# Will this change to a Trainium2 kernel pass its check?

The kernel runs 3 model parts in a row (unet, mamba780, pythia1b) on the 8 cores of one Trainium2 chip. It is written with Tile and Bass and kept as a source tree under src/, which a build step joins into one file. The check builds it, runs it in the instruction-level simulator with the race detector on, and compares the outputs with a reference. The source before the change passes.

## The change

~~~diff
--- a/src/common/exchange.py
+++ b/src/common/exchange.py
@@ -1,18 +1,19 @@
 from contextlib import contextmanager
 from src.common.types import GROUP
 LOCAL = 3
+SHORT = 2
 @contextmanager
-def opened(k, outs, pieces):
-    with k.tc.collective(replica_groups=GROUP, shared_outs=outs, sems=pieces + LOCAL) as cc:
+def opened(k, outs, pieces, stream=None):
+    with k.tc.collective(replica_groups=GROUP, shared_outs=outs, sems=pieces + (LOCAL if pieces > SHORT else 0), stream=stream) as cc:
         yield cc
 def exchange(k, cc, moves, form):
-    left, incs = k.nc.gpsimd.remote_dma_broadcast_local_sem_inc, []
+    left, incs, paced = k.nc.gpsimd.remote_dma_broadcast_local_sem_inc, [], len(moves) > SHORT
     for n, (out, in_, pattern, sizes) in enumerate(moves):
-        mine = cc.sems[n % LOCAL - LOCAL]
-        if n >= LOCAL:
+        mine = cc.sems[n % LOCAL - LOCAL] if paced else None
+        if paced and n >= LOCAL:
             cc.wait_inc(mine, left, acquire_for_writing=[moves[n - LOCAL][1]], block_collective=True)
         incs.append(cc.remote_dma_broadcast_einops(out, in_, remote_sem=cc.sems[n], sizes=sizes, local_sem=mine, **{form: pattern}))
-    for n in range(max(0, len(moves) - LOCAL), len(moves)):
+    for n in range(len(moves) - LOCAL, len(moves)) if paced else ():
         cc.wait_inc(cc.sems[n % LOCAL - LOCAL], left, acquire_for_writing=[moves[n][1]], block_collective=True)
     for n, inc in enumerate(incs):
         cc.wait_inc(cc.sems[n], inc, acquire=[moves[n][0]])
--- a/src/mamba/gates.py
+++ b/src/mamba/gates.py
@@ -1,3 +1,4 @@
+from src.common.tables import ahead
 from src.common.types import FN
 from src.mamba.config import CHUNKS, ORDER, PAIRS, T
 def gate(k, n):
@@ -13,11 +14,12 @@
         nc.scalar.activation(s.gate[:, n, :], s.wtmp[:], FN.Silu).then_inc(k.act, 1)
 def grams(k):
     nc, s = k.nc, k.s
-    with k.tc.tile_critical(name="mamba_grams", done={(k.pe, 1): [s.bcall[:]], (k.act, 1): [s.gt[:], *k.whole(0)]}):
+    with k.tc.tile_critical(name="mamba_grams", done={(k.pe, 1): [s.bcall[:]], (k.act, 1): [s.gt[:], *k.whole(0)], (k.act, 2): [s.spare[:], s.mhalf[:]]}):
         for b, at, n in PAIRS:
             for q in range(4):
                 m = nc.tensor.matmul(k.bank(0, 128, n, at), lhsT=s.bcall[:, q, 128 * b : 128 * b + 128], rhs=s.bcall[:, 4 + q, T - n : T], start=q == 0, stop=q == 3)
         m.then_inc(k.pe, 1)
         nc.scalar.wait_ge(k.pe, 1)
         nc.scalar.copy(s.gt[:], k.bank(0, 128, 768)).then_inc(k.act, 1)
+        ahead(k, FN.Exp, 3).then_inc(k.act, 1)
 
--- a/src/mamba/output.py
+++ b/src/mamba/output.py
@@ -2,10 +2,12 @@
 from src.common.types import OP, X
 from src.mamba.config import EPS, OUT, TAIL
 INNER = 3072
+def send_tail(k):
+    s = k.s
+    with exchange.opened(k, [s.mg24all[:], s.ss24all[:]], 2) as cc:
+        exchange.gather(k, cc, [(s.mg24all[:], s.mg24[:].rearrange("p n t -> p (n t)"), "R p f -> S p R f", None), (s.ss24all[:], s.ss24[:], "R p f -> S (R p) f", None)])
 def tail(k):
     nc, s = k.nc, k.s
-    with exchange.opened(k, [s.mg24all[:], s.ss24all[:]], 2) as cc:
-        exchange.gather(k, cc, [(s.mg24all[:], s.mg24[:].rearrange("p n t -> p (n t)"), "R p f -> S p R f", None), (s.ss24all[:], s.ss24[:], "R p f -> S (R p) f", None)])
     done = {(k.pe, 2): [s.mg24all[:], s.ss24all[:], s.onesf[:], s.wmo[:]], (k.dve, 2): [s.y1t[:], s.r24[:], s.xres24[:], *k.whole(6, 7)], (k.pool, 1): [s.r24[:], s.mhalf[:]]}
     with k.tc.tile_critical(name="mamba_tail_out", done=done):
         for c in range(24):
--- a/src/mamba/ssd.py
+++ b/src/mamba/ssd.py
@@ -2,9 +2,9 @@
 from src.common.types import FN, OP
 from src.common.vectors import G_O
 from src.mamba.config import HEADS, PAIRS, T
-D, Y, SS = (1, 2, 4, 6, 9, 11), (3, 5, 7, 10, 12, 14), (8, 13, 15)
-E, SQ = (1, 2, 3, 5, 6, 8), (4, 7, 9)
-MM, W = (1, 2, 3, 7, 8, 12), (4, 9, 13)
+D, Y, SS = (1, 2, 4, 6, 8, 10), (3, 5, 7, 9, 12, 13), (11, 14, 15)
+E, SQ = (1, 2, 3, 4, 6, 7), (5, 8, 9)
+MM, W = (1, 2, 3, 4, 8, 9), (5, 10, 13)
 def tensor_engine(k):
     s, t = k.s, k.nc.tensor
     def d(h):
@@ -27,7 +27,7 @@
         for tt in range(3):
             m = t.matmul(k.bank(6, 128, 1, 3 * a + tt), lhsT=s.msq[:, 128 * tt : 128 * tt + 128], rhs=s.ones[:, 0:1], start=True, stop=True)
         m.then_inc(k.pe, 1)
-    d(0), d(1), y(0), d(2), y(1), d(3), y(2), ss(0), d(4), y(3), d(5), y(4), ss(1), y(5), ss(2)
+    d(0), d(1), y(0), d(2), y(1), d(3), y(2), d(4), y(3), d(5), ss(0), y(4), y(5), ss(1), ss(2)
 def scalar_engine(k):
     s, a = k.s, k.nc.scalar
     def exp(h):
@@ -40,7 +40,7 @@
         if n:
             a.wait_ge(k.pe, SS[n - 1])
         a.activation(s.msq[:], s.wtmp[:], FN.Square).then_inc(k.act, 1)
-    exp(0), exp(1), exp(2), square(0), exp(3), exp(4), square(1), exp(5), square(2)
+    exp(0), exp(1), exp(2), exp(3), square(0), exp(4), exp(5), square(1), square(2)
 def vector_engine(k):
     s, v = k.s, k.nc.vector
     def mm(h):
@@ -52,12 +52,13 @@
         v.wait_ge(k.pe, Y[2 * n + 1])
         if n:
             v.wait_ge(k.act, SQ[n - 1])
+            v.wait_ge(k.dve, W[n - 1] + 2)
         v.scalar_tensor_tensor(s.wtmp[:], s.act3[:, n, :], s.skipv[:, n : n + 1], k.bank(4 + n % 2, 128, T), OP.mult, OP.add).then_inc(k.dve, 1)
         v.wait_ge(k.dve, W[n])
         v.tensor_mul(s.wtmp[:], s.wtmp[:], s.gate[:, n, :]).then_inc(k.dve, 1)
         v.wait_ge(k.dve, W[n] + 1)
         v.tensor_scalar(getattr(s, f"mloc{n}")[:], s.wtmp[:], s.vm[:, G_O + n : G_O + n + 1], None, OP.mult).then_inc(k.dve, 1)
-    mm(0), mm(1), mm(2), tile(0), mm(3), mm(4), tile(1), mm(5), tile(2)
+    mm(0), mm(1), mm(2), mm(3), tile(0), mm(4), mm(5), tile(1), tile(2)
     v.wait_ge(k.pe, SS[2])
     v.tensor_copy(s.ssrow[:], k.bank(6, 128, 9)).then_inc(k.dve, 1)
 def mix(k, loads):
--- a/src/pythia/intake.py
+++ b/src/pythia/intake.py
@@ -4,10 +4,11 @@
 from src.common.vectors import COLS
 from src.common.warm import busy
 from src.pythia.config import B, EPS
-def receive(k):
+def receive(k, make):
     s = k.s
     dst = s.yg[:, 0:1536].rearrange("b (r f) -> b r f", r=8)
     with exchange.opened(k, [dst], 1) as cc:
+        make(k)
         exchange.gather(k, cc, [(dst, s.y1t[:], "R p f -> S p R f", None)])
 def norm(k):
     nc, s = k.nc, k.s
--- a/src/schedule.py
+++ b/src/schedule.py
@@ -34,9 +34,9 @@
     m_pr.project(k, loads.project(k))
     m_in.local_moves(k)
     m_tail.tail(k, loads.tail(k))
+    m_out.send_tail(k)
     gates.gate(k, 0)
-    m_out.tail(k)
-    p_in.receive(k)
+    p_in.receive(k, m_out.tail)
     gates.gate(k, 1)
 def pythia(k):
     p_in.norm(k)
--- a/src/unet/proj.py
+++ b/src/unet/proj.py
@@ -49,6 +49,6 @@
         exchange.gather(k, cc, exchange.channels(xf, s.y0a, s.y0b, 384))
 def send_rows(k):
     rows = k.y0d[:, 0:1280].rearrange("(a p) c -> p a c", p=128)
-    with exchange.opened(k, [rows], 1) as cc:
+    with exchange.opened(k, [rows], 1, stream="rows") as cc:
         exchange.gather(k, cc, [(rows, k.s.y0tok[:], "R p a c -> S p a (R c)", None)])
 
~~~

## Review

The change touches the exchange helper, the mamba gates, the tail, the ssd order, the pythia intake and the row send. The question: in what order does src/schedule.py issue these pieces, and which function follows which?

~~~text
$ cat -n src/schedule.py | sed -n '1,70p'
1	from src import last, loads
2	from src.common import consts, stream, vectors
3	from src.mamba import gates, intake as m_in, output as m_out, project as m_pr, ssd, steps, tail as m_tail
4	from src.pythia import cache, heads, intake as p_in, output as p_out
5	from src.unet import attention as u_at, conv, intake as u_in, proj, qkv as u_qkv
6	def run(k):
7	    with k.tc.manual_schedule():
8	        unet(k)
9	        mamba(k)
10	        pythia(k)
11	def unet(k):
12	    stream.start(k, loads.start(k), vectors.residues(k), loads.first(k))
13	    consts.first(k)
14	    consts.second(k)
15	    k.read_index()
16	    stream.vectors(k, "unet_biases", vectors.heads(k), loads.second(k))
17	    u_in.intake(k)
18	    conv.first(k, loads.conv0(k), consts.third)
19	    stream.vectors(k, "mamba_vectors", vectors.mamba(k))
20	    vectors.turn_heads(k)
21	    conv.second(k, loads.conv1(k))
22	    stream.vectors(k, "pythia_vectors", vectors.pythia(k))
23	    u_qkv.project(k, loads.qkv(k))
24	    u_at.attend(k, loads.scores(k), loads.keys(k))
25	    vectors.turn_mamba(k)
26	    steps.prepare(k)
27	    vectors.turn_pythia(k)
28	    m_in.prepare(k)
29	    proj.output(k)
30	    m_pr.taps(k)
31	    cache.turn_keys(k, 0, 6, (6, 7))
32	def mamba(k):
33	    proj.send_rows(k)
34	    m_pr.project(k, loads.project(k))
35	    m_in.local_moves(k)
36	    m_tail.tail(k, loads.tail(k))
37	    gates.gate(k, 0)
38	    m_out.tail(k)
39	    p_in.receive(k)
40	    gates.gate(k, 1)
41	def pythia(k):
42	    p_in.norm(k)
43	    gates.gate(k, 2)
44	    gates.grams(k)
45	    cache.turn_keys(k, 6, 12, (6, 7))
46	    ssd.mix(k, loads.mix(k))
47	    heads.heads(k)
48	    k.nc.sync.dma_start(out=k.o[0][:, :], in_=k.y0d[:, 0:1280])
49	    p_in.residual(k)
50	    p_out.down(k)
51	    m_out.scales(k)
52	    last.last(k)
~~~

src/schedule.py issues mamba at lines 32-40 and pythia at 41-52, with proj.send_rows at 33, m_out.tail at 38, p_in.receive at 39 and ssd.mix at 46. The ssd order is renumbered by hand in the change. The question: what are the waits, banks and increments of src/mamba/ssd.py on the tensor, scalar and vector engines before the change, so that each count can be recomputed?

~~~text
$ cat -n src/mamba/ssd.py | sed -n '1,80p'
1	from src.common import exchange, stream
2	from src.common.types import FN, OP
3	from src.common.vectors import G_O
4	from src.mamba.config import HEADS, PAIRS, T
5	D, Y, SS = (1, 2, 4, 6, 9, 11), (3, 5, 7, 10, 12, 14), (8, 13, 15)
6	E, SQ = (1, 2, 3, 5, 6, 8), (4, 7, 9)
7	MM, W = (1, 2, 3, 7, 8, 12), (4, 9, 13)
8	def tensor_engine(k):
9	    s, t = k.s, k.nc.tensor
10	    def d(h):
11	        if h >= 2:
12	            t.wait_ge(k.act, E[h - 2])
13	        for b, at, n in PAIRS:
14	            out = k.bank(2 * (h % 2), 128, n, at)
15	            t.matmul(out, lhsT=s.sel[:, h, :], rhs=s.parts[:, T - n : T], start=True, stop=False)
16	            t.matmul(out, lhsT=s.parts[:, 128 * b : 128 * b + 128], rhs=s.nsel[:, h : h + 1].broadcast_to([128, n]), start=False, stop=False)
17	            m = t.matmul(k.bank(2 * (h % 2), 128, 128, at), lhsT=s.ident[:], rhs=s.negmask[:], start=False, stop=True)
18	        m.then_inc(k.pe, 1)
19	    def y(h):
20	        t.wait_ge(k.dve, MM[h])
21	        for i, (b, at, n) in enumerate(sorted(PAIRS)):
22	            m = t.matmul(k.bank(4 + h // 2 % 2, 128, n, T - n)[64 * (h % 2) : 64 * (h % 2) + 64], lhsT=s.vdt[:, b, 64 * h : 64 * h + 64], rhs=s.mm[:, h % 2, at : at + n],
23	                         start=i == 0, stop=i == 2)
24	        m.then_inc(k.pe, 1)
25	    def ss(a):
26	        t.wait_ge(k.act, SQ[a])
27	        for tt in range(3):
28	            m = t.matmul(k.bank(6, 128, 1, 3 * a + tt), lhsT=s.msq[:, 128 * tt : 128 * tt + 128], rhs=s.ones[:, 0:1], start=True, stop=True)
29	        m.then_inc(k.pe, 1)
30	    d(0), d(1), y(0), d(2), y(1), d(3), y(2), ss(0), d(4), y(3), d(5), y(4), ss(1), y(5), ss(2)
31	def scalar_engine(k):
32	    s, a = k.s, k.nc.scalar
33	    def exp(h):
34	        a.wait_ge(k.pe, D[h])
35	        if h >= 2:
36	            a.wait_ge(k.dve, MM[h - 2])
37	        a.activation(s.dx[:, h % 2, :], k.bank(2 * (h % 2), 128, 768), FN.Exp).then_inc(k.act, 1)
38	    def square(n):
39	        a.wait_ge(k.dve, W[n] + 1)
40	        if n:
41	            a.wait_ge(k.pe, SS[n - 1])
42	        a.activation(s.msq[:], s.wtmp[:], FN.Square).then_inc(k.act, 1)
43	    exp(0), exp(1), exp(2), square(0), exp(3), exp(4), square(1), exp(5), square(2)
44	def vector_engine(k):
45	    s, v = k.s, k.nc.vector
46	    def mm(h):
47	        v.wait_ge(k.act, E[h])
48	        if h >= 2:
49	            v.wait_ge(k.pe, Y[h - 2])
50	        v.tensor_mul(s.mm[:, h % 2, :], s.dx[:, h % 2, :], s.gt[:]).then_inc(k.dve, 1)
51	    def tile(n):
52	        v.wait_ge(k.pe, Y[2 * n + 1])
53	        if n:
54	            v.wait_ge(k.act, SQ[n - 1])
55	        v.scalar_tensor_tensor(s.wtmp[:], s.act3[:, n, :], s.skipv[:, n : n + 1], k.bank(4 + n % 2, 128, T), OP.mult, OP.add).then_inc(k.dve, 1)
56	        v.wait_ge(k.dve, W[n])
57	        v.tensor_mul(s.wtmp[:], s.wtmp[:], s.gate[:, n, :]).then_inc(k.dve, 1)
58	        v.wait_ge(k.dve, W[n] + 1)
59	        v.tensor_scalar(getattr(s, f"mloc{n}")[:], s.wtmp[:], s.vm[:, G_O + n : G_O + n + 1], None, OP.mult).then_inc(k.dve, 1)
60	    mm(0), mm(1), mm(2), tile(0), mm(3), mm(4), tile(1), mm(5), tile(2)
61	    v.wait_ge(k.pe, SS[2])
62	    v.tensor_copy(s.ssrow[:], k.bank(6, 128, 9)).then_inc(k.dve, 1)
63	def mix(k, loads):
64	    s = k.s
65	    dst = [s.mgall0, s.mgall1, s.mgall2, s.ssall]
66	    src = [s.mloc0, s.mloc1, s.mloc2, s.ssrow]
67	    with exchange.opened(k, [d[:] for d in dst], 4) as cc:
68	        inner = [s.dx[:], s.mm[:], s.wtmp[:], s.msq[:]]
69	        done = {(k.pe, 15): [*inner, s.sel[:], s.nsel[:], s.parts[:], s.ident[:], s.negmask[:], s.vdt[:], s.ones[:]], (k.act, 9): [*inner, *k.whole(0, 2)],
70	                (k.dve, 16): [*inner, s.gt[:], s.act3[:], s.skipv[:], s.gate[:], s.vm[:], s.ssrow[:], *k.whole(4, 5, 6)]}
71	        for n in range(3):
72	            done[(k.dve, W[n] + 2)] = [src[n][:]]
73	        with k.tc.tile_critical(name="mamba_mix", done=done):
74	            stream.issue(k, done, loads)
75	            tensor_engine(k)
76	            scalar_engine(k)
77	            vector_engine(k)
78	        exchange.gather(k, cc, [(d[:], x[:], "R p f -> S p R f", None) for d, x in zip(dst, src)])
~~~

Lines 5-7 of src/mamba/ssd.py hold counts that the change renumbers, and lines 38-43, 51-62 wait on them; by the printed loop orders the new tuples match the new order, and the open points are wtmp, msq and bank 4. Other hazards are the sources of exchanges that lose the local wait, the rows stream order, and tail opened inside another collective. How does src/common/exchange.py use its semaphores?

~~~text
$ cat -n src/common/exchange.py | sed -n '1,40p'
1	from contextlib import contextmanager
2	from src.common.types import GROUP
3	LOCAL = 3
4	@contextmanager
5	def opened(k, outs, pieces):
6	    with k.tc.collective(replica_groups=GROUP, shared_outs=outs, sems=pieces + LOCAL) as cc:
7	        yield cc
8	def exchange(k, cc, moves, form):
9	    left, incs = k.nc.gpsimd.remote_dma_broadcast_local_sem_inc, []
10	    for n, (out, in_, pattern, sizes) in enumerate(moves):
11	        mine = cc.sems[n % LOCAL - LOCAL]
12	        if n >= LOCAL:
13	            cc.wait_inc(mine, left, acquire_for_writing=[moves[n - LOCAL][1]], block_collective=True)
14	        incs.append(cc.remote_dma_broadcast_einops(out, in_, remote_sem=cc.sems[n], sizes=sizes, local_sem=mine, **{form: pattern}))
15	    for n in range(max(0, len(moves) - LOCAL), len(moves)):
16	        cc.wait_inc(cc.sems[n % LOCAL - LOCAL], left, acquire_for_writing=[moves[n][1]], block_collective=True)
17	    for n, inc in enumerate(incs):
18	        cc.wait_inc(cc.sems[n], inc, acquire=[moves[n][0]])
19	def gather(k, cc, moves):
20	    exchange(k, cc, moves, "repeat")
21	def scatter(k, cc, moves):
22	    exchange(k, cc, moves, "rearrange")
23	def channels(pieces, a, b, cols):
24	    rows = [a[32 * r : 32 * r + 32, 0:cols] for r in range(4)] + [b[:, 0:cols]]
25	    return [(pieces[r][:, :, 0:cols], rows[r], "R (p c) f -> S (R p) c f", dict(c=2, p=16)) for r in range(5)]
~~~

src/common/exchange.py lines 11-16 give each piece a local semaphore and wait with acquire_for_writing on its source; with at most two pieces the change drops both. The question, so that the unguarded source and the stream name can be judged: in which files and lines of the library is the collective context written, with stream, shared_outs and the slots?

~~~text
$ grep -rnE 'shared_outs|collective_wait_slots|take_collective_slots|stream: str|_order_token' lib/concourse
(library or docs, not printed)
~~~

The grep pointed to lib/concourse/tile.py lines 608-841 for the collective context. The question: what do lines 596-675 say about stream and the sends whose source may still be read?

~~~text
$ cat -n lib/concourse/tile.py | sed -n '596,675p'
(library or docs, not printed)
~~~

Lines 603-667 of tile.py show that a send without its own local semaphore gets one of Tile's few completion semaphores, with tracking of its source. With no entry given, successive collectives that agree in groups, alternate_barrier_sems and stream name share a token, while one that differs from them in its stream name has another; between the two, a ring slot or kept semaphore that both take and DMA queues in common give an order. The question: which lines of src open a collective or call the exchange helpers, with how many pieces, and which lines use the names spare, mhalf, y0tok and y1t?

~~~text
$ grep -rnE 'opened\(|exchange\.(gather|scatter)|tc\.collective|remote_|s\.spare|mhalf|y0tok|y1t\b|ahead\(' src
src/mamba/intake.py:47:    k.nc.gpsimd.tensor_tensor(k.s.rt[:, 4:7], k.s.rt[:, 0:3], k.s.mhalf[:].broadcast_to([128, 3]), OP.pow).then_inc(k.pool, 1)
src/mamba/output.py:7:    with exchange.opened(k, [s.mg24all[:], s.ss24all[:]], 2) as cc:
src/mamba/output.py:8:        exchange.gather(k, cc, [(s.mg24all[:], s.mg24[:].rearrange("p n t -> p (n t)"), "R p f -> S p R f", None), (s.ss24all[:], s.ss24[:], "R p f -> S (R p) f", None)])
src/mamba/output.py:9:    done = {(k.pe, 2): [s.mg24all[:], s.ss24all[:], s.onesf[:], s.wmo[:]], (k.dve, 2): [s.y1t[:], s.r24[:], s.xres24[:], *k.whole(6, 7)], (k.pool, 1): [s.r24[:], s.mhalf[:]]}
src/mamba/output.py:18:        nc.gpsimd.tensor_tensor(s.r24[:, 1:2], s.r24[:, 0:1], s.mhalf[0:TAIL], OP.pow).then_inc(k.pool, 1)
src/mamba/output.py:20:        nc.vector.scalar_tensor_tensor(s.y1t[:], k.bank(6, TAIL, OUT), s.r24[:, 1:2], s.xres24[:], OP.mult, OP.add).then_inc(k.dve, 1)
src/mamba/output.py:23:    done = {(k.pool, 1): [s.r2[:], s.mhalf[:]], (k.dve, 2): [s.ssall[:], s.r2[:]]}
src/mamba/output.py:29:        nc.gpsimd.tensor_tensor(s.r2[:, 3:6], s.r2[:, 0:3], s.mhalf[:].broadcast_to([128, 3]), OP.pow).then_inc(k.pool, 1)
src/mamba/project.py:75:    ahead(k, FN.Softplus)
src/mamba/project.py:80:    ahead(k, FN.Silu, 1)
src/mamba/project.py:87:    ahead(k, FN.Exp, 2).then_inc(k.act, 1)
src/mamba/project.py:91:    with exchange.opened(k, [s.bcall[:]], 1) as cc:
src/mamba/project.py:93:                (k.act, 15): [s.bcl[:]], (k.act, 20): [*x, s.spare[:], s.act3[:], s.gate24[:], s.dtv[:], s.sq[:], s.rbc[:], s.dtc[:], s.mhalf[:], *k.whole(0, 2, 7)],
src/mamba/project.py:95:                (k.pool, 1): [s.rt[:], s.mhalf[:]]}
src/mamba/project.py:101:        exchange.gather(k, cc, [(s.bcall[:], s.bcl[:], "R p f -> S p R f", None)])
src/mamba/plan.py:47:    ("y1t", "act", 31488, (24, 192), BF),
src/mamba/ssd.py:67:    with exchange.opened(k, [d[:] for d in dst], 4) as cc:
src/mamba/ssd.py:78:        exchange.gather(k, cc, [(d[:], x[:], "R p f -> S p R f", None) for d, x in zip(dst, src)])
src/last.py:5:    with exchange.opened(k, [*(m_out.rows(k, tt) for tt in range(3)), p_out.gathered(k)], 4) as cc:
src/last.py:7:        exchange.gather(k, cc, moves)
src/pythia/intake.py:10:    with exchange.opened(k, [dst], 1) as cc:
src/pythia/intake.py:11:        exchange.gather(k, cc, [(dst, s.y1t[:], "R p f -> S p R f", None)])
src/pythia/intake.py:16:    done = {(k.pe, 1): [s.pn[:], s.ident[:], s.ones[:], *k.whole(6)], (k.dve, 10): [s.ha[:]], (k.dve, 14): [s.hm[:], *used, *k.whole(5)], (k.pool, 1): [s.lmv[:], s.mhalf[:]]}
src/pythia/intake.py:27:        nc.gpsimd.tensor_tensor(s.lmv[:, 3:4], s.lmv[:, 2:3], s.mhalf[0:B], OP.pow).then_inc(k.pool, 1)
src/pythia/output.py:7:    with exchange.opened(k, [s.parts8[:]], 1) as cc:
src/pythia/output.py:19:        exchange.scatter(k, cc, [(s.parts8[:], s.part[:], "R p (S f) -> S p R f", None)])
src/pythia/heads.py:89:            (k.act, 2): [s.hid[:], s.up[:], s.pex[:], s.sm[:], s.spare[:], s.mhalf[:]]}
src/pythia/heads.py:95:        ahead(k, FN.Gelu_apprx_tanh)
src/common/tables.py:1:def ahead(k, function, n=0):
src/common/tables.py:2:    return k.nc.scalar.activation(k.s.spare[:, n : n + 1], k.s.mhalf[:], function)
src/common/consts.py:9:    ("mhalf", "const", 1152, (128, 1), F32),
src/common/consts.py:36:    g.memset(s.mhalf[:], -0.5)
src/common/exchange.py:5:def opened(k, outs, pieces):
src/common/exchange.py:6:    with k.tc.collective(replica_groups=GROUP, shared_outs=outs, sems=pieces + LOCAL) as cc:
src/common/exchange.py:9:    left, incs = k.nc.gpsimd.remote_dma_broadcast_local_sem_inc, []
src/common/exchange.py:14:        incs.append(cc.remote_dma_broadcast_einops(out, in_, remote_sem=cc.sems[n], sizes=sizes, local_sem=mine, **{form: pattern}))
src/common/groupnorm.py:32:    nc.gpsimd.tensor_tensor(n[:, RSTD : RSTD + 1], n[:, VAR : VAR + 1], k.s.mhalf[:], OP.pow).then_inc(k.pool, 1)
src/common/groupnorm.py:41:    return [s.nrm[:], s.uvec[:], s.ga[:], s.gb[:], s.mhalf[:], s.identf[:], s.epsc[:]]
src/unet/proj.py:12:    with exchange.opened(k, [p[:] for p in xf], 5) as cc:
src/unet/proj.py:14:                (k.dve, 1): [s.y0a[:]], (k.dve, 2): [s.y0b[:], s.x1a[:], s.x1b[:], s.uvec[:], *k.whole(0, 2)], (k.act, 3): [s.y0tok[:], s.pb[:], *k.whole(2, 4, 5)]}
(55 lines in all)
~~~

The grep shows openings with one piece in src/mamba/project.py 91, src/pythia/intake.py 10, src/pythia/output.py 7, two in src/mamba/output.py 7, four in ssd.py 67 and last.py 5, five in proj.py 12; ahead writes spare from mhalf. Fifteen of 55 lines were cut. Where does src/mamba/plan.py place y1t, mg24all and ss24all, and who shares those bytes?

~~~text
$ cat -n src/mamba/plan.py | sed -n '1,75p'
1	from src.common.types import BF, F32
2	TENSORS = [
3	    ("wz", "w_mamba", 0, (128, 12, 384), BF),
4	    ("wmo", "w_mamba", 9216, (128, 24, 192), BF),
5	    ("wu", "w_mamba", 18432, (128, 12, 384), BF),
6	    ("wdt", "w_mamba", 33024, (128, 12, 6), BF),
7	    ("wdb", "w_mamba", 33184, (128, 12, 128), BF),
8	    *[(f"xf{n}", "late", 2560 + 1536 * n, (128, 2, 384), BF) for n in range(5)],
9	    ("mgall0", "late", 0, (128, 8, 384), BF),
10	    ("mgall1", "late", 6144, (128, 8, 384), BF),
11	    ("mgall2", "w_mamba", 0, (128, 8, 384), BF),
12	    ("xg", "act", 0, (128, 12, 384), BF),
13	    ("sel5", "w_unet", 15616, (26, 5, 128), BF),
14	    ("act3", "act", 10752, (128, 3, 384), BF),
15	    ("bcall", "w_unet", 4096, (32, 8, 384), BF),
16	    ("gate", "act", 14592, (128, 3, 384), BF),
17	    ("rbc", "act", 16896, (128, 384), F32),
18	    ("parts", "act", 18432, (128, 384), BF),
19	    ("vdt", "act", 19200, (128, 3, 384), BF),
20	    ("gt", "act", 21504, (128, 768), BF),
21	    *[(f"mloc{n}", "act", 23040 + 768 * n, (128, 384), BF) for n in range(3)],
22	    ("xres", "act", 25344, (128, 3, 192), BF),
23	    *[(f"y1_{n}", "act", 26496 + 384 * n, (128, 192), BF) for n in range(3)],
24	    ("u", "act", 27648, (128, 3, 400), BF),
25	    ("ub", "act", 30048, (128, 400), BF),
26	    ("bcl", "act", 30848, (32, 384), BF),
27	    ("sq", "act", 31648, (128, 4, 384), BF),
28	    ("dtv", "act", 34720, (96, 384), F32),
29	    ("run", "act", 36256, (96, 384), F32),
30	    ("rem", "act", 37792, (96, 384), F32),
31	    ("hi", "act", 39328, (96, 384), BF),
32	    ("rt", "act", 40096, (128, 8), F32),
33	    ("dtt", "act", 40128, (128, 3, 6), F32),
34	    ("pexp", "act", 40224, (96, 6, 24), BF),
35	    ("gate24", "act", 40512, (128, 3, 24), F32),
36	    ("xres24", "late", 10240, (24, 192), BF),
37	    ("ones96", "late", 10624, (96, 384), F32),
38	    ("g24", "act", 27648, (128, 3, 24), BF),
39	    ("ex24", "act", 27808, (128, 3, 6, 24), BF),
40	    ("m24", "act", 28672, (128, 3, 6, 24), BF),
41	    ("w24", "act", 29536, (128, 3, 24), F32),
42	    ("q24", "act", 29824, (128, 3, 24), BF),
43	    ("mg24", "act", 29984, (128, 3, 24), BF),
44	    ("ss24", "act", 30144, (1, 24), F32),
45	    ("mg24all", "act", 30240, (128, 8, 72), BF),
46	    ("ss24all", "act", 31392, (8, 24), F32),
47	    ("y1t", "act", 31488, (24, 192), BF),
48	    ("r24", "act", 31872, (24, 2), F32),
49	    ("dx", "act", 27648, (128, 2, 768), BF),
50	    ("mm", "act", 30720, (128, 2, 768), BF),
51	    ("wtmp", "act", 33792, (128, 384), F32),
52	    ("msq", "act", 35328, (128, 384), BF),
53	    ("ssrow", "act", 36096, (128, 9), F32),
54	    ("ssall", "const", 9504, (128, 8, 9), F32),
55	    ("r2", "act", 36160, (128, 6), F32),
56	]
~~~

src/mamba/plan.py lines 45-50 place mg24all, ss24all and y1t in act under dx and mm of lines 49-50, so the two landing buffers and the sent source y1t lie under bytes that ssd.mix writes later; the sent sources mg24 and ss24 (lines 43-44) lie under dx too. Back to the rows stream: at which lines of tile.py do the definition of the collective itself, the size of the slot ring and the waits of its ready signal stand?

~~~text
$ grep -rnE 'def (collective|_collective|_ready|_open_collective|_take|_wait_slots|_refuse)|COLLECTIVE_(SLOTS|RING|SEM)|slots = |another stream|same stream' lib/concourse/tile.py
(library or docs, not printed)
~~~

The grep pointed to tile.py 2266-2559 for the collective, its allocation and its release, and to 2282, which speaks of a source that a core overwrites and of another stream. The question: what do lines 2266-2345 say of two streams?

~~~text
$ cat -n lib/concourse/tile.py | sed -n '2266,2345p'
(library or docs, not printed)
~~~

The open points are the ready signal's waits and the interleaving of streams. The question for lines 2346-2425: which slots does the ready signal wait out?

~~~text
$ cat -n lib/concourse/tile.py | sed -n '2346,2425p'
(library or docs, not printed)
~~~

Lines 2341-2425 of tile.py show that the ready signal waits for arrivals announced by then on its own slots and on those of the collective before it with its key, apart from settled ones, and that nesting is not allowed; send_tail closes before receive opens. The question for the local moves of src/mamba/intake.py, which src/schedule.py issues at line 35: how are they ordered behind the arrivals of the rows, by Tile or by a section of their own?

~~~text
$ cat -n src/mamba/intake.py | sed -n '1,30p'
1	import concourse.bass as bass
2	from src.common.types import FN, OP
3	from src.mamba.config import CHUNKS, CUT, D, EPS, ORDER, OUT, T, UH
4	def chunk(s, c):
5	    return getattr(s, f"xf{c % 5}")[:, c // 5, :]
6	def prepare(k):
7	    g, s = k.nc.gpsimd, k.s
8	    g.memset(s.sel5[:], 0.0)
9	    g.affine_select(out=s.sel5[:], in_=s.sel5[:], compare_op=OP.not_equal, fill=1.0, base=0, pattern=[[-1, 5], [1, 128]], channel_multiplier=-5)
10	    g.memset(s.u[:, :, UH - 3 : UH], 0.0)
11	    g.memset(s.ub[:, UH - 3 : UH], 0.0)
12	    g.memset(s.ones96[:], 1.0)
13	    g.memset(s.parts[96:128], 0.0)
14	def local_moves(k):
15	    nc, s = k.nc, k.s
16	    nc.sync.dma_start(out=k.y0d[:, 1280:1536], in_=k.y0d[:, 0:256])
17	    mine = bass.ds(k.pid * OUT, OUT)
18	    nc.sync.dma_start(out=s.xres24[:], in_=k.y0d[CUT:T, mine])
19	    nc.sync.dma_start(out=s.xres[:], in_=k.y0d[0:T, mine].rearrange("(a p) c -> p a c", p=128))
20	def repeat(k):
21	    for n in range(2):
22	        for a in range(5):
23	            m = k.nc.tensor.matmul(k.bank(n, 128, T), lhsT=k.s.sel5[:, a, :], rhs=chunk(k.s, 2 * a + n)[0:26], start=a == 0, stop=a == 4)
24	        m.then_inc(k.pe, 1)
25	def gains(k):
26	    for i, c in enumerate(ORDER):
27	        if c >= 10:
28	            k.nc.vector.wait_ge(k.pe, i)
29	        k.nc.vector.tensor_scalar(k.s.xg[:, c, :], chunk(k.s, c) if c < 10 else k.bank(c - 10, 128, T), k.s.gamf[:, c : c + 1], None, OP.mult).then_inc(k.dve, 1)
30	def squares(k):
~~~

Lines 16-19 of src/mamba/intake.py are plain Tile DMAs behind the acquired rows, so the marker orders them. The question for tile.py 2426-2505: does the ready signal carry shared_outs as writes, so that peers' writes of mg24all wait for the unpaced send that reads bcl under them?

~~~text
$ cat -n lib/concourse/tile.py | sed -n '2426,2505p'
(library or docs, not printed)
~~~

Lines 2481-2492 of tile.py show the first ready signal, HBM pairs aside, releasing the shared buffers and given the listed slots to wait for, so a signal for mg24all likely follows the tracked read of bcl. No read line shows a hazard that fires; the semaphore pool was not counted, so it stays open. Does the changed kernel pass?

## Verdict

1. The change drops local semaphores for exchanges of one or two pieces, gives the rows their own stream, sends the tail before gate 0, opens receive ahead of m_out.tail, adds an Exp lookahead and reorders ssd.
2. Sources: exchange.py 11-16 waited locally before. tile.py 632-642 now gives such a send a Tile completion semaphore with tracking. This covers y1t and mg24 under dx and mm, and bcl under mg24all (plan.py 26, 43-50). The first ready signal, HBM pairs aside, releases shared outputs (tile.py 2482-2489).
3. Rows: project's ready signal no longer shares their token. The marker still acquires y0d[:, 0:1280], which intake.py 16 and schedule.py 48 read, and on a retaken slot the arrivals announced by then are waited out, unless settled (tile.py 2422-2428).
4. Receive: collectives do not nest, since send_tail closes first.
5. Lookahead: done lists spare and mhalf at act 2.
6. Ssd weighs most. New D, Y, SS, E, SQ, MM and W match the new orders. y(4) overwrites bank 4 at MM 8, after W 5. tile(1) lost the cover of mm(3), but waits for 5+2=7, and tile(2) for 10+2=12. No cycle appears.
7. Open: semaphore pool size, likely harmless.

Forecast: passes.

## The check

~~~text
tile_stack_unet_mamba780_pythia1b.py: 36 modules, 1573 lines
Relative error of output 0 in the simulator: 3.061e-03
Relative error of output 1 in the simulator: 4.607e-03
Relative error of output 2 in the simulator: 5.397e-03
1 passed
~~~

## What the pass rests on

The check passed, so no hazard fired. The leading candidate is the new wait on W[n - 1] + 2 in src/mamba/ssd.py, between the third vector instruction of one tile and the overwrite of wtmp by the next. The question: do the pages in docs say whether two accesses of one engine need a semaphore between them?

~~~text
$ grep -rnE 'same[- ]engine|race detector|RaceCondition|within one engine|own semaphore|pipelin.*(write|read)' docs/trainium-docs/programming-models
(library or docs, not printed)
~~~

Line 118 of 02-tile.md says that Tile adds no waits inside a section, not even within one engine; it did not show whether the simulator's detector treats a read followed by a write on one engine as ordered. The question: which lines of lib/concourse decide that?

~~~text
$ grep -rnE 'RaceCondition|same[- ]engine.*(order|race|read|write|pipeline|overlap)|write.after.read|\bWAR\b.*engine' lib/concourse
(library or docs, not printed)
~~~

The grep pointed to lib/concourse/race_detector.pyi lines 41-141 and did not show the rule for one engine. The question for lines 56-135: does the detector count the program order of one engine as an order between a read of wtmp and a later write?

~~~text
$ cat -n lib/concourse/race_detector.pyi | sed -n '56,135p'
(library or docs, not printed)
~~~

Those lines did not show whether the program order of one engine counts, so that stays open here, and a run can tell. In src/mamba/ssd.py mm(3), now ahead of tile(0), has lost the count above the third instruction of tile(0), and the new wait replaced it. The question: does the kernel fail without that wait?

The wait on W[n - 1] + 2 in tile keeps the overwrite of wtmp behind the vector instruction that reads wtmp into mloc of the tile before. Y[3] rests on MM[3] = 4 now, below 7, where the old MM[3] = 7 lay above W[0] + 2 = 6; SQ[0] covers count 6. Y[5] rests on MM[5] = 9, below 12, and SQ[1] covers 11. Without the wait, no semaphore orders that read before the overwrite, and the race detector should likely stop the run at wtmp.

~~~diff
--- a/src/mamba/ssd.py
+++ b/src/mamba/ssd.py
@@ -52,7 +52,6 @@
         v.wait_ge(k.pe, Y[2 * n + 1])
         if n:
             v.wait_ge(k.act, SQ[n - 1])
-            v.wait_ge(k.dve, W[n - 1] + 2)
         v.scalar_tensor_tensor(s.wtmp[:], s.act3[:, n, :], s.skipv[:, n : n + 1], k.bank(4 + n % 2, 128, T), OP.mult, OP.add).then_inc(k.dve, 1)
         v.wait_ge(k.dve, W[n])
         v.tensor_mul(s.wtmp[:], s.wtmp[:], s.gate[:, n, :]).then_inc(k.dve, 1)
~~~

Data race: RaceCondition on wtmp in the vector engine, between the tensor_scalar that writes mloc0 and the scalar_tensor_tensor of tile(1), likely on all workers; if one engine's order counts, the check passes.

~~~text
tile_stack_unet_mamba780_pythia1b.py: 36 modules, 1572 lines
E   concourse.bass_interp.WorkerRaceCondition: Worker process crashed during simulation: 1 (exit code 1), 2 (exit code 1), 3 (exit code 1), 4 (exit code 1), 5 (exit code 1), 6 (exit code 1), 7 (exit code 1), 8 (exit code 1)
E   Worker 1 raised bass_rust.RaceCondition: Single-core race (core 0)
E   WRITE(timed_kernel/wtmp_235) without proper synchronization with prior op READ(timed_kernel/wtmp_235) which is DVE instruction #161, but this WRITE is only synchronized with DVE instructions through #160.
E   Prior Instruction I-2553 : DVE TensorScalarPtr wait:S[dve]>=129 out=[dt.bfloat16@timed_kernel/mloc0_201_set:[[384, 128], [1, 384]]] in=[dt.float32@timed_kernel/wtmp_235_set:[[384, 128], [1, 384]], dt.float32@timed_kernel/vm_120_set+16:[[19, 128], [1, 1]]] op0=AluOpType.mult reverse0=False op1=AluOpType.bypass reverse1=False apply_transpose=False is_tensor_scalar_addr=False is_scalar_tensor_tensor=False is_tensor_tensor_scan=False negate_second_output=False  update:S[dve]++1 layer=timed_kernel
E   Current Instruction I-2562 : DVE TensorScalarPtr wait:S[pe]>=110 out=[dt.float32@timed_kernel/wtmp_235_set:[[384, 128], [1, 384]]] in=[dt.bfloat16@timed_kernel/act3_194_set+384:[[1152, 128], [1, 384]], dt.float32@timed_kernel/skipv_118_set+1:[[3, 128], [1, 1]], dt.float32@bank5_set:[[512, 128], [1, 384]]] op0=AluOpType.mult reverse0=False op1=AluOpType.add reverse1=False apply_transpose=False is_tensor_scalar_addr=False is_scalar_tensor_tensor=True is_tensor_tensor_scan=False negate_second_output=False  update:S[dve]++1 layer=timed_kernel
E   Prior READ AP: PhysicalAccessPattern(ap=[[384, 128], [1, 384]], offset=0, dtype=dt.float32, dynamic_ap_info=None, memref='timed_kernel/wtmp_235', memsetref='timed_kernel/wtmp_235_set', shape_register=None, bass_ap=None)
E   Current WRITE AP: PhysicalAccessPattern(ap=[[384, 128], [1, 384]], offset=0, dtype=dt.float32, dynamic_ap_info=None, memref='timed_kernel/wtmp_235', memsetref='timed_kernel/wtmp_235_set', shape_register=None, bass_ap=None)
E   Shadow view of prior READ:1667
E   Shadow view of current WRITE:1667
E   Prior Instruction Traceback:
E     File "test_sim_stack_unet_mamba780_pythia1b.py", line 1161, in test_tile_stack_unet_mamba780_pythia1b
E       _rtest()
E     File "test_sim_stack_unet_mamba780_pythia1b.py", line 867, in test_tile_stack_unet_mamba780_pythia1b
E       _ret = tile_stack_unet_mamba780_pythia1b_kernel(tc, ins, outs)
E     File "src/main.py:27, in tile_stack_unet_mamba780_pythia1b_kernel
E       schedule__run(k)
E     File "src/schedule.py:10, in schedule__run
E       schedule__pythia(k)
E     File "src/schedule.py:46, in schedule__pythia
E       mamba_ssd__mix(k, loads__mix(k))
E     File "src/mamba/ssd.py:77, in mamba_ssd__mix
E       mamba_ssd__vector_engine(k)
E     File "src/mamba/ssd.py:60, in mamba_ssd__vector_engine
E       mm(0), mm(1), mm(2), mm(3), tile(0), mm(4), mm(5), tile(1), tile(2)
E     File "src/mamba/ssd.py:59, in tile
E       v.tensor_scalar(getattr(s, f"mloc{n}")[:], s.wtmp[:], s.vm[:, common_vectors__G_O + n : common_vectors__G_O + n + 1], None, common_types__OP.mult).then_inc(k.dve, 1)
E   Current Instruction Traceback:
E     File "test_sim_stack_unet_mamba780_pythia1b.py", line 1161, in test_tile_stack_unet_mamba780_pythia1b
E       _rtest()
E     File "test_sim_stack_unet_mamba780_pythia1b.py", line 867, in test_tile_stack_unet_mamba780_pythia1b
E       _ret = tile_stack_unet_mamba780_pythia1b_kernel(tc, ins, outs)
E     File "src/main.py:27, in tile_stack_unet_mamba780_pythia1b_kernel
E       schedule__run(k)
E     File "src/schedule.py:10, in schedule__run
E       schedule__pythia(k)
E     File "src/schedule.py:46, in schedule__pythia
E       mamba_ssd__mix(k, loads__mix(k))
E     File "src/mamba/ssd.py:77, in mamba_ssd__mix
E       mamba_ssd__vector_engine(k)
E     File "src/mamba/ssd.py:60, in mamba_ssd__vector_engine
...
E     File "src/mamba/ssd.py:55, in tile
E       v.scalar_tensor_tensor(s.wtmp[:], s.act3[:, n, :], s.skipv[:, n : n + 1], k.bank(4 + n % 2, 128, mamba_config__T), common_types__OP.mult, common_types__OP.add).then_inc(k.dve, 1)
E   caused by RuntimeError: in instruction I-2562: OpDebugInfo(OpDebugInfoData { op_name: None, tensorizer_id: None, filename: Some("tile_stack_unet_mamba780_pythia1b.py"), lineno: Some(680), bass_funcname: Some("mamba_ssd__vector_engine.<locals>.tile"), kernel_name: Some("test_tile_stack_unet_mamba780_pythia1b:timed_kernel"), 
E   (The other workers' errors are in this exception's `raised`, and on stderr.)
1 failed
~~~

## Why

In src/mamba/ssd.py the change puts mm(3) ahead of tile(0), so Y[3], which tile(1) waits for, rests on k.dve count MM[3] = 4, below count 7 of tile(0)'s last read of wtmp; SQ[0] rests on 6. The added wait on k.dve for W[n - 1] + 2 reaches 7 there, and with it the check passed. With only that wait removed, the run raised a RaceCondition: the overwrite of wtmp in tile(1) was synchronized through DVE instruction #160, and the read of wtmp by the tensor_scalar that writes mloc0 was #161. It stopped there, so tile(2) is not isolated. In these versions the overwrite of wtmp held where the k.dve count waited for, directly or through the tensor engine, reached the previous tile's last read, and raced where it stopped one short.

Read before the verdict: src/schedule.py:1-70, src/mamba/ssd.py:1-80, src/common/exchange.py:1-40, lib/concourse/tile.py:596-675, src/mamba/plan.py:1-75, lib/concourse/tile.py:2266-2345, lib/concourse/tile.py:2346-2425, src/mamba/intake.py:1-30, lib/concourse/tile.py:2426-2505.
